# Will this change to a Trainium2 kernel pass its check?

The kernel runs 3 model parts in a row (loftr, citri, dsdec) on the 8 cores of one Trainium2 chip. It is written with Tile and Bass and kept as a source tree under src/, which a build step joins into one file. The check builds it, runs it in the instruction-level simulator with the race detector on, and compares the outputs with a reference. The source before the change passes.

## The change

~~~diff
--- a/src/common/exchange.py
+++ b/src/common/exchange.py
@@ -7,6 +7,12 @@
             cc.wait_inc(recv, inc, acquire=[dst])
         return cc.last_trigger
 GATHER = dict(repeat="R p f -> S p R f")
+def probe(k, i, sem, value):
+    pool = k.nc.gpsimd
+    for arm in pool.switch_core_id(n=CHIP_ARMS):
+        pool.wait_ge(sem, value)
+        pool.remote_sem_update(remote_sem=getattr(k.pair, f"dbg{i}"), local_sem=k.sent.dbg, **target(arm, arm.logical % 8 ^ 1))
+    pool.wait_ge(getattr(k.pair, f"dbg{i}"), 16)
 def to_partner(k, ready, dst, src, there, credit=None, more=None):
     pool = k.nc.gpsimd
     for arm in pool.switch_core_id(n=CHIP_ARMS):
--- a/src/common/kernel.py
+++ b/src/common/kernel.py
@@ -19,7 +19,7 @@
         self.ring = [tc.alloc_semaphore(f"ring{i}") for i in range(RING)]
         self.go = tc.alloc_semaphore("go")
         self.small, self.fin, self.mark = sems("small", SMALL), sems("fin", SECTIONS), sems("mark", MARKS)
-        self.far, self.sent, self.own = sems("far", ROWS, fresh=True), sems("sent", ROWS + " pair"), sems("own", "y0 y1")
-        self.pair = sems("pair", "credit h3 parts", fresh=True)
+        self.far, self.sent, self.own = sems("far", ROWS, fresh=True), sems("sent", ROWS + " pair dbg"), sems("own", "y0 y1")
+        self.pair = sems("pair", "credit h3 parts dbg0 dbg1 dbg2 dbg3 dbg4", fresh=True)
         self.y1 = tc.nc.dram_tensor("y1_every", [1024, 1024], BF)
 
--- a/src/schedule.py
+++ b/src/schedule.py
@@ -3,7 +3,7 @@
 from src.citri import norm as norm2
 from src.citri import out as out2
 from src.citri import plan as plan2
-from src.common import consts, rows, stream
+from src.common import consts, exchange, rows, stream
 from src.common.kernel import START
 from src.common.sections import close, section, solo
 from src.dsdec import cache, context, final, latent, scores, vectors, weights
@@ -68,17 +68,22 @@
         wo, up, rest = load.weights(k, "w_o", "w_mup", "w_mdown")
         stream.run(k, plan1.WO, [wo, load3.cache(k, 0), *stream.pieces(up), load3.cache(k, 1), *stream.pieces(rest)])
         n = load2.taps(k, n)
-        n = conv.diagonals(k, n, range(8))
-        n = down.begin(k, n)
+        pool = n
         n = state.total(k, n)
+        exchange.probe(k, 0, k.pe, n.pe)
         n = query.mix(k, n)
         n = o = oproj.run(k, n)
+        exchange.probe(k, 1, k.pe, n.pe)
+        n2 = conv.diagonals(k, pool, range(8))
+        n2 = down.begin(k, n2)
+        n = n._replace(pool=n2.pool)
         late = []
         def more(n):
             late.extend((n.pe, ((0, 7, n.act - 1, 0),)))
             return cache.turned(k, n, 1, late[1])
         n = mlp.norm(k, n, *between(k, 0, (3, 4, 0, 0)), more)
         n = mlp.up(k, n)
+        exchange.probe(k, 2, k.pe, n.pe)
         n = cache.copied(k, n, 1, late[1], late[0], alone=True)
         vectors.vectors(k)
         n = vectors.turn(k, n)
@@ -87,11 +92,13 @@
         stream.run(k, plan2.WDOWN, load2.second(k, o.pe))
         stream.run(k, plan3.WUK, [load3.keys(k), *load3.queries(k)])
         down.bias(k)
+        exchange.probe(k, 3, k.pe, n.pe)
         n, ready = conv.edges(k, n)
         n = load2.columns(k, vectors.columns(k, n, 2), 3)
         n = conv.run(k, n, ready)
         c = n.pe
         n = norm2.bias(k, vectors.blank(k, n))
+        exchange.probe(k, 4, k.pe, c)
         k.nc.gpsimd.nop().then_inc(k.mark.begun, 1)
         pe, one, two = [], ((4, 6, n.act + 5, 0),), []
         def fill(i, n):
~~~

## Review

The diff adds exchange.probe to src/common/exchange.py, six dbg semaphores in src/common/kernel.py (dbg0 to dbg4 in pair, dbg in sent), and moves conv.diagonals and down.begin in src/schedule.py. What stands in the schedule around the last two hunks?

~~~text
$ cat -n src/schedule.py | sed -n '40,119p'
40	        n = kv.keys(k, n, 0, e.act)
41	        n = p = kv.first(k, n, 1)
42	        n = e = kv.power(k, n, 1, m.dve)
43	        n = kv.values(k, n, 0, p.pe)
44	        n = p = kv.second(k, n, 1)
45	        f = n
46	        n = kv.keys(k, n, 1, e.act)
47	        n = kv.values(k, n, 1, p.pe)
48	        consts.warm(k, 5, 4)
49	        kv.state(k, f, 0, k.mark.state)
50	        n = kv.state(k, n, 1, k.mark.state)
51	        n = query.project(k, n)
52	        n = load.columns(k, n)
53	        n = oproj.begin(k, n)
54	        n = consts.means(k, n)
55	        close(k, n, "state")
56	    return n
57	def between(k, b, bank):
58	    before = []
59	    def wait(n):
60	        before.append(n.pe)
61	        return cache.turned(k, n, b, (bank,))
62	    return wait, lambda n: cache.copied(k, n, b, (bank,), before[0], alone=True)
63	def second(k, n):
64	    a = k.a
65	    with section(k, "dense", "4567", plan1.DENSE + plan2.DENSE, ("begun", 1, "h3 y0r"), ("norm3", 1, "wup", "0123")):
66	        k.nc.sync.wait_ge(k.dve, n.dve)
67	        n = mlp.bias(k, n)
68	        wo, up, rest = load.weights(k, "w_o", "w_mup", "w_mdown")
69	        stream.run(k, plan1.WO, [wo, load3.cache(k, 0), *stream.pieces(up), load3.cache(k, 1), *stream.pieces(rest)])
70	        n = load2.taps(k, n)
71	        n = conv.diagonals(k, n, range(8))
72	        n = down.begin(k, n)
73	        n = state.total(k, n)
74	        n = query.mix(k, n)
75	        n = o = oproj.run(k, n)
76	        late = []
77	        def more(n):
78	            late.extend((n.pe, ((0, 7, n.act - 1, 0),)))
79	            return cache.turned(k, n, 1, late[1])
80	        n = mlp.norm(k, n, *between(k, 0, (3, 4, 0, 0)), more)
81	        n = mlp.up(k, n)
82	        n = cache.copied(k, n, 1, late[1], late[0], alone=True)
83	        vectors.vectors(k)
84	        n = vectors.turn(k, n)
85	        n = mlp.down(k, n)
86	        stream.run(k, plan2.WUP, [*load2.up(k), *(load3.cache(k, b) for b in range(2, 4))])
87	        stream.run(k, plan2.WDOWN, load2.second(k, o.pe))
88	        stream.run(k, plan3.WUK, [load3.keys(k), *load3.queries(k)])
89	        down.bias(k)
90	        n, ready = conv.edges(k, n)
91	        n = load2.columns(k, vectors.columns(k, n, 2), 3)
92	        n = conv.run(k, n, ready)
93	        c = n.pe
94	        n = norm2.bias(k, vectors.blank(k, n))
95	        k.nc.gpsimd.nop().then_inc(k.mark.begun, 1)
96	        pe, one, two = [], ((4, 6, n.act + 5, 0),), []
97	        def fill(i, n):
98	            pe.append(n.pe)
99	            if i == 0:
100	                return out.copy(k, out.turn(k, n), n.pe + 2, (0,))
101	            if i == 1:
102	                return cache.turned(k, n, 2, one)
103	            if i == 2:
104	                n = cache.copied(k, n, 2, one, pe[1], alone=True)
105	                two.append((7, 4, 0, n.dve))
106	                return n
107	            k.nc.scalar.wait_ge(k.act, n.act)
108	            k.nc.scalar.nop().then_inc(k.mark.norm3, 1)
109	            k.nc.scalar.preload_act_table_set("gelu_apprx_tanh_and_others")
110	            return out.copy(k, cache.turned(k, n, 3, two), pe[0] + 2, (1, 2))
111	        n = norm2.run(k, n, c, fill)
112	        k.nc.vector.wait_ge(k.dve, n.dve)
113	        k.nc.vector.nop().then_inc(k.mark.h3, 1)
114	        k.nc.scalar.wait_ge(k.act, n.act)
115	        k.nc.scalar.nop().then_inc(k.mark.y0r, 1)
116	        close(k, n, "dense")
117	    k.tc.no_sync_barrier()
118	    return n, pe[3], two
119	def half(k, n, pe, two):
~~~

Lines 71 to 75 show conv.diagonals and down.begin running before state.total, query.mix and oproj.run; the counts' meaning and the gpsimd queue were not shown. The added probe lies beside to_partner in src/common/exchange.py. What do the existing helpers there send, and what do they wait on?

~~~text
$ cat -n src/common/exchange.py | sed -n '1,70p'
1	from src.common.cores import CHIP_ARMS, engines, target
2	EVERY = [list(range(8))]
3	def broadcast(tc, *moves):
4	    with tc.collective(replica_groups=EVERY, shared_outs=[dst for dst, _, _ in moves], sems=len(moves)) as cc:
5	        incs = [cc.remote_dma_broadcast_einops(dst, src, remote_sem=recv, **pattern) for (dst, src, pattern), recv in zip(moves, cc.sems)]
6	        for (dst, _, _), recv, inc in zip(moves, cc.sems, incs):
7	            cc.wait_inc(recv, inc, acquire=[dst])
8	        return cc.last_trigger
9	GATHER = dict(repeat="R p f -> S p R f")
10	def to_partner(k, ready, dst, src, there, credit=None, more=None):
11	    pool = k.nc.gpsimd
12	    for arm in pool.switch_core_id(n=CHIP_ARMS):
13	        other = target(arm, arm.logical % 8 ^ 1)
14	        assert engines(arm, arm.logical % 8 ^ 1) == 16
15	        for sem, value in ready:
16	            pool.wait_ge(sem, value)
17	        pool.remote_dma(dst, src, remote_sem=there, local_sem=k.sent.pair, **other)
18	        if credit:
19	            pool.remote_sem_update(remote_sem=credit, local_sem=k.sent.pair, **other)
20	        if more:
21	            more(arm)
~~~

Lines 10 to 21 show to_partner waiting on the ready list, then sending a remote_dma and an optional remote_sem_update against k.sent.pair; the increment sizes were not shown. Where in src/ do the pair, sent, to_partner and remote_sem_update names of the diff occur?

~~~text
$ grep -rnE 'k\.pair|k\.sent|to_partner|remote_sem_update|trigger|remote_dma|k\.far|fresh|collective|local_sem' src
src/citri/down.py:67:    k.nc.vector.wait_ge(k.pair.parts, HALF)
src/citri/up.py:11:        nc.tensor.wait_ge(k.pair.h3, HALF)
src/citri/pair.py:6:        exchange.to_partner(k, ((k.mark.h3, 1),), k.a.h3p[:], k.a.h3[:], k.pair.h3, k.pair.credit, more)
src/citri/pair.py:7:        k.nc.gpsimd.nop().then_inc(k.mark.pair, 1)
src/citri/pair.py:11:        exchange.to_partner(k, ((k.pair.credit, HALF), (k.act, n.act), (k.dve, n.dve)), k.a.precv[:], k.a.psend[:], k.pair.parts)
src/schedule.py:204:    pair.norm(k, lambda arm: rows.arm_sends(k, arm, out.places(k), k.far.y0, k.sent.y0, ((k.mark.y0r, 1),)), *out.every(k), a.y0r[:])
src/schedule.py:215:        rows.landed(k, out.every(k), k.far.y0, 3, (k.own.y0, 48), k.mark.y0)
src/schedule.py:221:        rows.send(k, (out2.places(k, k.y1), k.far.y1, k.sent.y1, ((k.mark.y1r, 1),)))
src/schedule.py:245:        rows.landed(k, [k.y1[:, :]], k.far.y1, 2, (k.own.y1, 32), k.mark.y1)
src/schedule.py:251:        k.nc.gpsimd.wait_ge(k.sent.pair, 48)
src/common/rows.py:9:            pool.remote_dma(dst, src, remote_sem=far, local_sem=sent, **target(arm, 0))
src/common/exchange.py:4:    with tc.collective(replica_groups=EVERY, shared_outs=[dst for dst, _, _ in moves], sems=len(moves)) as cc:
src/common/exchange.py:5:        incs = [cc.remote_dma_broadcast_einops(dst, src, remote_sem=recv, **pattern) for (dst, src, pattern), recv in zip(moves, cc.sems)]
src/common/exchange.py:8:        return cc.last_trigger
src/common/exchange.py:10:def to_partner(k, ready, dst, src, there, credit=None, more=None):
src/common/exchange.py:17:        pool.remote_dma(dst, src, remote_sem=there, local_sem=k.sent.pair, **other)
src/common/exchange.py:19:            pool.remote_sem_update(remote_sem=credit, local_sem=k.sent.pair, **other)
src/common/kernel.py:22:        self.far, self.sent, self.own = sems("far", ROWS, fresh=True), sems("sent", ROWS + " pair"), sems("own", "y0 y1")
src/common/kernel.py:23:        self.pair = sems("pair", "credit h3 parts", fresh=True)
src/dsdec/final.py:9:    rows.send(k, (places, k.far.fs, k.sent.fs, ((k.dve, n.dve),)), ends=((k.sent.y0, 3), (k.sent.y1, 2), (k.sent.fs, 1)))
src/dsdec/final.py:15:    nc.vector.wait_ge(k.far.fs, arrivals(1))
~~~

The grep shows k.sent.pair awaited at src/schedule.py:251 and the fresh pair semaphores created at src/common/kernel.py:23; nothing printed waits on k.sent.dbg. How does sems allocate fresh and ordinary semaphores?

~~~text
$ cat -n src/common/kernel.py | sed -n '1,60p'
1	from collections import namedtuple
2	from types import SimpleNamespace
3	from src.common.arena import Arena
4	from src.common.ops import BF
5	Counts = namedtuple("Counts", "pe act dve pool")
6	START = Counts(0, 0, 0, 0)
7	RING = 8
8	SMALL = "gains taps citri dsdec edge x0 x1 loftr keys values latent bdown"
9	SECTIONS = "state dense pair gate attend project mlp final"
10	MARKS = "begun keep0 keep1 norm3 state gate kvs qs mixs os hid3 pair y0 y0r y1r h3 parts rows1 y1 out0 out1 out2 out3"
11	ROWS = "y0 y1 fs"
12	class Kernel:
13	    def __init__(self, tc, ins, outs):
14	        def sems(kind, names, **options):
15	            return SimpleNamespace(**{n: tc.alloc_semaphore(f"{kind}_{n}", **options) for n in names.split()})
16	        self.tc, self.nc, self.ins, self.outs = tc, tc.nc, ins, outs
17	        self.a = Arena(tc.nc)
18	        self.pe, self.act, self.dve, self.pool = (tc.alloc_semaphore(f"at_{n}") for n in Counts._fields)
19	        self.ring = [tc.alloc_semaphore(f"ring{i}") for i in range(RING)]
20	        self.go = tc.alloc_semaphore("go")
21	        self.small, self.fin, self.mark = sems("small", SMALL), sems("fin", SECTIONS), sems("mark", MARKS)
22	        self.far, self.sent, self.own = sems("far", ROWS, fresh=True), sems("sent", ROWS + " pair"), sems("own", "y0 y1")
23	        self.pair = sems("pair", "credit h3 parts", fresh=True)
24	        self.y1 = tc.nc.dram_tensor("y1_every", [1024, 1024], BF)
~~~

The grep shows that k.sent.pair is awaited at src/schedule.py:251 with value 48, while no printed line awaits the added k.sent.dbg. What does the end of the kernel wait for?

~~~text
$ cat -n src/schedule.py | sed -n '196,256p'
196	        consts.warm(k, 3, 24)
197	        close(k, n, "attend")
198	    return n
199	def run(k):
200	    a = k.a
201	    n = first(k)
202	    state.gather(k)
203	    n, *two = second(k, n)
204	    pair.norm(k, lambda arm: rows.arm_sends(k, arm, out.places(k), k.far.y0, k.sent.y0, ((k.mark.y0r, 1),)), *out.every(k), a.y0r[:])
205	    stream.release(k)
206	    with solo(k, "keep0", *out.every(k), a.y0r[:]):
207	        rows.keep(k, out.places(k), k.own.y0, (k.mark.y0r, 1))
208	        k.nc.sync.nop().then_inc(k.mark.keep0, 1)
209	    k.tc.no_sync_barrier()
210	    n = half(k, n, *two)
211	    gate.gather(k)
212	    stream.release(k)
213	    pair.parts(k, n)
214	    with solo(k, "y0", *out.every(k)):
215	        rows.landed(k, out.every(k), k.far.y0, 3, (k.own.y0, 48), k.mark.y0)
216	    rows.store(k, out.stores(k))
217	    n = third(k, n)
218	    query3.scatter(k)
219	    stream.release(k)
220	    with solo(k, "rows1", k.y1[:, :], a.y1r[:]):
221	        rows.send(k, (out2.places(k, k.y1), k.far.y1, k.sent.y1, ((k.mark.y1r, 1),)))
222	        k.nc.gpsimd.nop().then_inc(k.mark.rows1, 1)
223	    k.tc.no_sync_barrier()
224	    n = fourth(k, n)
225	    with solo(k, "keep1", k.y1[:, :], a.y1r[:]):
226	        rows.keep(k, out2.places(k, k.y1), k.own.y1, (k.mark.y1r, 1))
227	        k.nc.sync.nop().then_inc(k.mark.keep1, 1)
228	    k.tc.no_sync_barrier()
229	    oproj3.gather_mix(k)
230	    with section(k, "project", "34", plan3.PROJECT, ("os", 1, "os")):
231	        n = oproj3.oproj(k, n, k.mark.os)
232	        consts.warm(k, 3, 32)
233	        close(k, n, "project")
234	    oproj3.gather_o(k)
235	    stream.release(k)
236	    with section(k, "mlp", "2356", plan3.MLP, ("hid3", 1, "hid3")):
237	        stream.behind(k, 4)
238	        stream.run(k, plan3.WDOWN, load3.sixth(k))
239	        consts.warm(k, 6, 16)
240	        n = mlp3.norm(k, n)
241	        n = mlp3.gate(k, n, k.mark.hid3)
242	        consts.warm(k, 6, 24)
243	        close(k, n, "mlp")
244	    with solo(k, "y1", k.y1[:, :]):
245	        rows.landed(k, [k.y1[:, :]], k.far.y1, 2, (k.own.y1, 32), k.mark.y1)
246	    sent = mlp3.gather_hidden(k)
247	    rows.store(k, [(k.outs[1][:, :], k.y1[:, :])], sent, max_dma_last_dim=512)
248	    with section(k, "final", "01234", plan3.FINAL, *((f"out{q}", 1, f"y2r{q}") for q in range(4))):
249	        n = d = down3.down(k, n)
250	        final.send(k, d)
251	        k.nc.gpsimd.wait_ge(k.sent.pair, 48)
252	        consts.warm(k, 1, 30)
253	        n = final.total(k, n)
254	        close(k, n, "final")
255	    for q in range(4):
256	        k.nc.scalar.dma_start(out=k.outs[2][:, q * 512:q * 512 + 512], in_=k.a.y2r[q][:])
~~~

Lines 249 to 254 wait for k.sent.pair at 48 and mention no dbg; src/common/kernel.py:22-23 passes fresh=True to pair and no option to sent. Open hazards: the end-of-kernel clear of sent.dbg without a wait, a blocked gpsimd queue, and moved pool counts. Where does lib/ define alloc_semaphore and fresh?

~~~text
$ grep -rnE 'fresh|def remote_sem_update|def alloc_semaphore|def switch_core_id|unordered|semaphore race|local_sem' lib/concourse
(library or docs, not printed)
~~~

The grep pointed to lib/concourse/open_sends.py, lines 2, 167 and 654, on sends that count on a local_sem, and to lib/concourse/tile_rust.pyi, lines 734 to 748, on alloc_semaphore and fresh. The five probes leave k.sent.dbg without a printed wait. On what condition does the code around line 654 refuse a kernel?

~~~text
$ cat -n lib/concourse/open_sends.py | sed -n '596,672p'
(library or docs, not printed)
~~~

Lines 649 to 660 of lib/concourse/open_sends.py hold the text of a refusal that concerns a reset of the descriptor rings; the full rule for Bacc's resets was not shown. The grep pointed to lines 2 and 167 of that file. Which sends are counted?

~~~text
$ cat -n lib/concourse/open_sends.py | sed -n '1,75p'
(library or docs, not printed)
~~~

Lines 1 to 6 of lib/concourse/open_sends.py say which sends are judged, and lines 21 to 25 list three instruction classes as sends; neither the class of remote_sem_update nor the full rule for the reset points was shown. The moved pool counts and the value 16 are open too. Where in src/ do gpsimd, pool counts, HALF and the moved functions occur?

~~~text
$ grep -rnE 'gpsimd|pool\b|HALF =|def (diagonals|begin|target|engines|arrivals)\(|CHIP_ARMS =' src
src/citri/down.py:8:def begin(k, n):
src/citri/down.py:10:    k.nc.gpsimd.memset(a.pat[:, 0:6], 1.0).then_inc(k.pool, 1)
src/citri/down.py:11:    k.nc.gpsimd.memset(a.pat[:, 6:7], 128.0).then_inc(k.pool, 1)
src/citri/down.py:12:    k.nc.gpsimd.memset(a.pat[:, 7:14], 0.0).then_inc(k.pool, 1)
src/citri/down.py:13:    return n._replace(pool=n.pool + 3)
src/citri/gate.py:11:    nc.gpsimd.wait_ge(k.pool, n.pool)
src/citri/gate.py:12:    nc.gpsimd.tensor_copy(a.e2s[:, X].rearrange("p (b c) -> p b c", b=4), a.y0o[:, :, NEXT]).then_inc(mark, 1)
src/citri/conv.py:5:def diagonals(k, n, blocks):
src/citri/conv.py:6:    k.nc.gpsimd.wait_ge(k.act, n.act)
src/citri/conv.py:9:        k.nc.gpsimd.affine_select(out=k.a.diag[:, b], in_=spread(taps, 2, 128), compare_op=OP.is_equal, fill=0.0, base=0,
src/citri/conv.py:10:                                  pattern=[[0, TAPS], [-1, 128]], channel_multiplier=1).then_inc(k.pool, 1)
src/citri/conv.py:11:    return n._replace(pool=n.pool + len(blocks))
src/citri/conv.py:15:    for engine, sem, h, (first, m, e) in ((nc.gpsimd, k.pool, 0, early), (nc.gpsimd, k.pool, 0, late), (nc.vector, k.dve, 1, early), (nc.gpsimd, k.pool, 1, late)):
src/citri/conv.py:21:        nc.gpsimd.tensor_copy(a.y0o[:, :, at:at + m], a.y0c[:, :, first:first + m]).then_inc(k.pool, 1)
src/citri/conv.py:23:    ready = (((k.pool, n.pool + 2),), ((k.pool, n.pool + 3), (k.dve, n.dve + 1)))
src/citri/conv.py:24:    return n._replace(dve=n.dve + 1, pool=n.pool + 5), ready
src/citri/pair.py:3:HALF = 16
src/citri/pair.py:7:        k.nc.gpsimd.nop().then_inc(k.mark.pair, 1)
src/citri/pair.py:12:        k.nc.gpsimd.nop().then_inc(k.mark.parts, 1)
src/schedule.py:37:        k.nc.tensor.wait_ge(k.pool, 3)
src/schedule.py:95:        k.nc.gpsimd.nop().then_inc(k.mark.begun, 1)
src/schedule.py:222:        k.nc.gpsimd.nop().then_inc(k.mark.rows1, 1)
src/schedule.py:251:        k.nc.gpsimd.wait_ge(k.sent.pair, 48)
src/common/cores.py:3:CHIP_ARMS = 128
src/common/cores.py:6:def target(arm, rank):
src/common/cores.py:9:def engines(arm, rank=0):
src/common/cores.py:11:def arrivals(count):
src/common/sections.py:8:    for engine, sem, count in ((k.nc.tensor, k.pe, n.pe), (k.nc.scalar, k.act, n.act), (k.nc.vector, k.dve, n.dve), (k.nc.gpsimd, k.pool, n.pool)):
src/common/stream.py:22:    k.nc.gpsimd.nop().then_inc(k.go, 1)
src/common/rows.py:4:    pool, rank = k.nc.gpsimd, arm.logical % 8
src/common/rows.py:7:            pool.wait_ge(sem, value)
src/common/rows.py:9:            pool.remote_dma(dst, src, remote_sem=far, local_sem=sent, **target(arm, 0))
src/common/rows.py:10:        pool.nop().then_inc(far, arrivals(len(places[rank])))
src/common/rows.py:12:    for arm in k.nc.gpsimd.switch_core_id(n=CHIP_ARMS):
src/common/rows.py:16:            k.nc.gpsimd.wait_ge(sem, engines(arm) * count)
src/common/consts.py:14:    nc.gpsimd.memset(a.ident[:], 0.0).then_inc(k.pool, 1)
src/common/consts.py:15:    nc.gpsimd.wait_ge(k.pool, n.pool + 1)
src/common/consts.py:16:    nc.gpsimd.affine_select(out=a.ident[:], in_=a.ident[:], compare_op=OP.not_equal, fill=1.0, base=0, pattern=[[-1, 128]], channel_multiplier=1).then_inc(k.pool, 1)
src/common/consts.py:17:    nc.gpsimd.memset(a.hT[:, :, NP:], 0.0).then_inc(k.pool, 1)
src/common/consts.py:18:    return n._replace(dve=n.dve + 8, pool=n.pool + 3)
(68 lines in all)
~~~

The grep shows HALF = 16 at src/citri/pair.py:3, pool additions of 8 and 3 in moved functions, and a wait loop over sends at src/common/rows.py:12-16; remote_sem_update's class was not shown. Where do docs say when rings are reset?

~~~text
$ grep -rnE 'REBASE|remote_sem_update|_where_bacc_resets|open_sends|rebase' docs
(library or docs, not printed)
~~~

The grep pointed to docs/trainium-docs/programming-models/02-tile.md, lines 87 and 171; line 171 names REBASE. Where resets stand was not shown. Where does lib/concourse/open_sends.py place resets, and how does it use its send classes?

~~~text
$ grep -rnE '[Rr]eset.*(end|exit|first|Tile|context|arm)|_SENDS|_where_bacc_resets|_counted\(|[Tt]hat sends' lib/concourse/open_sends.py
(library or docs, not printed)
~~~

The grep pointed to lib/concourse/open_sends.py, line 163 for a test against the send classes and lines 402 to 418 for the rule by which Bacc's resets are predicted; line 334 marks a block that holds a step of kind first or reset. What does that rule decide for sends in core-id arms, and what does it say about the end of the kernel?

~~~text
$ cat -n lib/concourse/open_sends.py | sed -n '400,478p'
(library or docs, not printed)
~~~

Lines 438 to 451 of lib/concourse/open_sends.py pick, for one core, the blocks with a predicted reset from among those that send or reset; the kernel's end is not among them. The end clear of sent.dbg and the class of remote_sem_update stay open. Does the check report a semaphore fault on the unawaited sent.dbg?

## Verdict

1. The change adds five partner signals on the gpsimd queue, each counting its completion on k.sent.dbg, and moves conv.diagonals and down.begin behind oproj.run.
2. Moved counts: src/citri/conv.py:5-11 and src/citri/down.py:8-13 add 8 and 3 to k.pool, and the grep shows no gpsimd line in state.total, query.mix or oproj.run, though its output stopped at 40 of 68 lines. Their count likely stays right. Whether diag or pat overlaps another tile at the later time was not read and stays open.
3. Blocking: each probe waits for k.pe and then for 16 on its own dbg semaphore; HALF = 16 at src/citri/pair.py:3 agrees. A cycle is unlikely, but not every PE wait was read, so this stays open.
4. Completion: the base awaits k.sent.pair at 48 in src/schedule.py:251, and src/dsdec/final.py:9 passes the ends for y0, y1 and fs, awaited at src/common/rows.py:16. Neither the diff nor the base has a wait for k.sent.dbg, which is an ordinary semaphore (src/common/kernel.py:22). Waiting for the partner's signal does not order the own completion count.
5. This risk weighs most. The refusal worded in lib/concourse/open_sends.py, lines 649-660, concerns a ring reset, and lines 438-451 add none at the kernel's end. The clear at the end then likely races with the completion increments. A refusal at the close remains possible.

Forecast: semaphore race.

## The check

~~~text
tile_stack_loftr_citri_dsdec.py: 49 modules, 1755 lines
E   concourse.bass_interp.WorkerRaceCondition: Worker process crashed during simulation: 1 (exit code 1), 2 (exit code 1), 3 (exit code 1), 4 (exit code 1), 5 (exit code 1), 6 (exit code 1), 7 (exit code 1), 8 (exit code 1)
E   Worker 1 raised bass_rust.SemaphoreRace: Pool (I-8677) clears semaphore 164:sent_dbg from 80 to 0 but is not ordered after these increments of it, which may then land after it:
E     Pool (I-632) (incremented it to 16)
E     Pool (I-1064) (incremented it to 32)
E     Pool (I-1623) (incremented it to 48)
E     Pool (I-2114) (incremented it to 64)
E     Pool (I-2624) (incremented it to 80)
E   (The other workers' errors are in this exception's `raised`, and on stderr.)
1 failed
~~~

## Finding the cause

The check answered with a semaphore fault: Pool clears sent_dbg from 80 to 0 unordered after five Pool increments of 16. The neighbouring k.sent.pair is awaited in src/schedule.py. Which lines of the changed src/ name the two send semaphores or their waits?

~~~text
$ grep -rnE 'sent\.dbg|sent\.pair|exchange\.probe|pair dbg' src
src/schedule.py:73:        exchange.probe(k, 0, k.pe, n.pe)
src/schedule.py:76:        exchange.probe(k, 1, k.pe, n.pe)
src/schedule.py:86:        exchange.probe(k, 2, k.pe, n.pe)
src/schedule.py:95:        exchange.probe(k, 3, k.pe, n.pe)
src/schedule.py:101:        exchange.probe(k, 4, k.pe, c)
src/schedule.py:258:        k.nc.gpsimd.wait_ge(k.sent.pair, 48)
src/common/exchange.py:14:        pool.remote_sem_update(remote_sem=getattr(k.pair, f"dbg{i}"), local_sem=k.sent.dbg, **target(arm, arm.logical % 8 ^ 1))
src/common/exchange.py:23:        pool.remote_dma(dst, src, remote_sem=there, local_sem=k.sent.pair, **other)
src/common/exchange.py:25:            pool.remote_sem_update(remote_sem=credit, local_sem=k.sent.pair, **other)
src/common/kernel.py:22:        self.far, self.sent, self.own = sems("far", ROWS, fresh=True), sems("sent", ROWS + " pair dbg"), sems("own", "y0 y1")
~~~

The grep shows k.sent.dbg in one sending line, src/common/exchange.py:14, and its allocation, with no wait, while k.sent.pair is awaited at src/schedule.py:258. This patch adds the matching wait on gpsimd there. Does the check then accept the clear of sent_dbg?

The message names Pool instruction I-8677, which clears semaphore sent_dbg from 80 to 0 and is not ordered after five increments (I-632, I-1064, I-1623, I-2114, I-2624). Each of the five exchange.probe calls at src/schedule.py:73, 76, 86, 95 and 101 issues one remote_sem_update with local_sem=k.sent.dbg at src/common/exchange.py:14, and each adds 16, so 5 x 16 = 80. The grep over src/ shows no wait on that semaphore; the probe waits for the partner's signal on k.pair, which does not order the own completion count. k.sent.pair has its wait at src/schedule.py:258. The change set the fault off with the local_sem argument in probe.

~~~diff
--- a/src/schedule.py
+++ b/src/schedule.py
@@ -256,6 +256,7 @@
         n = d = down3.down(k, n)
         final.send(k, d)
         k.nc.gpsimd.wait_ge(k.sent.pair, 48)
+        k.nc.gpsimd.wait_ge(k.sent.dbg, 80)
         consts.warm(k, 1, 30)
         n = final.total(k, n)
         close(k, n, "final")
~~~

The wait for 80 on gpsimd orders all five completion counts ahead of the clear, so the semaphore race on sent_dbg should be gone. The check likely passes; a fault in the moved diagonals, hidden so far, remains possible.

~~~text
tile_stack_loftr_citri_dsdec.py: 49 modules, 1756 lines
Relative error of output 0 in the simulator: 2.717e-03
Relative error of output 1 in the simulator: 4.004e-03
Relative error of output 2 in the simulator: 4.572e-03
1 passed
~~~

## Why

In the changed src/common/exchange.py:14, probe gives remote_sem_update the local semaphore k.sent.dbg, and the five calls in src/schedule.py raise it by 16 each, to 80. The gpsimd wait that follows in probe is on k.pair's dbg semaphores, not on k.sent.dbg. The changed kernel stopped with SemaphoreRace: Pool clears sent_dbg from 80 to 0 and is not ordered after those five increments. With nothing added but wait_ge(k.sent.dbg, 80) on gpsimd, beside the wait for k.sent.pair at 48, the check passed, with the moved conv.diagonals and down.begin still in place. In these runs, the send count k.sent.dbg failed at its clear while no wait for its total stood on gpsimd, and held with one, as k.sent.pair did with its wait for 48.

Read before the verdict: src/schedule.py:40-119, src/common/exchange.py:1-70, src/common/kernel.py:1-60, src/schedule.py:196-256, lib/concourse/open_sends.py:596-672, lib/concourse/open_sends.py:1-75, lib/concourse/open_sends.py:400-478.
